# Will this change to a Trainium2 kernel pass its check?

The kernel runs 3 model parts in a row (retnet, hunyuan, clip) on the 8 cores of one Trainium2 chip. It is written with Tile and Bass and kept as a source tree under src/, which a build step joins into one file. The check builds it, runs it in the instruction-level simulator with the race detector on, and compares the outputs with a reference. The source before the change passes.

## The change

~~~diff
--- a/src/clip/attention.py
+++ b/src/clip/attention.py
@@ -4,7 +4,7 @@
 from src.common.planner import Cost, act, dve, mm
 from src.common.products import product, summed, turn
 from src.common.softmax import exponents
-from src.clip.config import CHUNKS, GROUP, HD, MASKED, MASK_TAIL, PAIRS, QK_SCALE, slots_of
+from src.clip.config import CHUNKS, GROUP, HD, MASKED, PAIRS, QK_SCALE, slots_of
 from src.clip.plan import v_tiles
 def key_runs(ch, s):
     return [(c, r) for c in CHUNKS for r in c.subs if r.row0 <= s.row0]
@@ -19,24 +19,22 @@
                     ps, a = (main, at) if at < 512 else (tail, at - 512)
                     product(L, ps[i * s.n:(i + 1) * s.n, a:a + r.n], [(q[lo:lo + HD, blk, s.q0:s.q0 + s.n], keys)])
             at += r.n
-def passes(s, width):
-    if s.n == P:
-        return [(0, width, 0)]
-    cut = 0 if width <= MASK_TAIL else width - 2 * s.n
-    return [(0, cut, None)] * (cut > 0) + [(cut, width, 512 + 2 * s.n - (width - cut))]
-def masked_minimum(L, s, rows, width, main, tail, mx):
+def masked_minimum(L, rows, width, main, tail, mx):
     dve, mask, sm = L.nc.vector, L.t["mask_run"], L.scratch("smask")
-    least = -MASKED
-    for lo, hi, at in passes(s, width):
-        src = main[:, lo:hi] if hi <= 512 else tail[:, lo - 512:hi - 512]
-        if at is None:
-            dve.tensor_scalar(sm[0:rows, lo:hi], src, -QK_SCALE, least, op0=ALU.mult, op1=ALU.min, accum_out=mx[0:rows, 0:1])
-            least = mx[0:rows, 0:1]
-        else:
-            dve.tensor_tensor_reduce(
-                sm[0:rows, lo:hi], src, mask[0:rows, at:at + hi - lo], scale=-QK_SCALE, scalar=least,
-                op0=ALU.add, op1=ALU.min, accum_out=mx[0:rows, 1:2],
-            )
+    if tail is None:
+        dve.tensor_tensor_reduce(
+            sm[:, :width], main[:], mask[:, 512 - width:512], scale=-QK_SCALE, scalar=-MASKED,
+            op0=ALU.add, op1=ALU.min, accum_out=mx[:, 1:2],
+        )
+    else:
+        dve.tensor_scalar(
+            sm[0:rows, :512], main[:], -QK_SCALE, -MASKED, op0=ALU.mult, op1=ALU.min,
+            accum_out=mx[0:rows, 0:1],
+        )
+        dve.tensor_tensor_reduce(
+            sm[0:rows, 512:width], tail[:], mask[0:rows, 512:], scale=-QK_SCALE,
+            scalar=mx[0:rows, 0:1], op0=ALU.add, op1=ALU.min, accum_out=mx[0:rows, 1:2],
+        )
     return sm
 def scores(L, ch, l, pair, s, done):
     nc, runs = L.nc, key_runs(ch, s)
@@ -56,14 +54,14 @@
     stats, tiles = L.scratch("rowmax", shape=[P, 4, len(groups)]), []
     rows = s.n * len(groups[0])
     def minima():
-        tiles.extend(masked_minimum(L, s, rows, width, main, tail, stats[:, :, g]) for g, (main, tail) in enumerate(banks))
+        tiles.extend(masked_minimum(L, rows, width, main, tail, stats[:, :, g]) for g, (main, tail) in enumerate(banks))
     def weights():
         for g, (heads, sm) in enumerate(zip(groups, tiles)):
             pr, mx = L.scratch("probs", ch), stats[0:rows, :, g]
             exponents(L, pr[0:rows, :width], sm[0:rows, :width], bias=mx[:, 1:2], scale=-1.0, total=mx[:, 2:3])
             done.append((pr, heads, rows, width // P))
     n = len(groups)
-    L.plan.later(Cost(("dve", n * dve(width, 0.1 * len(passes(s, width)))), rank=2), minima)
+    L.plan.later(Cost(("dve", n * dve(width, 0.1 * per_group)), rank=2), minima)
     L.plan.later(Cost(("act", n * act(width, 0.28)), rank=2, sets=("exp", l, ch.name, pair)), weights)
     yield Cost(("dve", 0.28 + width / 2300), needs=[("exp", l, ch.name, pair)], rank=2)
     nc.vector.reciprocal(stats[0:rows, 3, :], stats[0:rows, 2, :])
@@ -97,7 +95,7 @@
     values = []
     for c, r in runs:
         own, oth, half = v_tiles(L, c, r, l)
-        values += [L.t[f"v_tail{l}_{c.name}"][:]] if half else [own, oth]
+        values += [L.t[f"v_tail{l}"][:]] if half else [own, oth]
     terms = [(values[kt][:, pair[0] * HD:pair[0] * HD + rows], pt[:, kt, :]) for kt in range(tiles)]
     out = summed(L, "mm", [rows, cols], terms)
     bias = L.col("b_v4", l) if pair == PAIRS[-1] else L.col("b_v01", l)[:, pair[0] // 2:pair[0] // 2 + 1]
--- a/src/clip/config.py
+++ b/src/clip/config.py
@@ -13,7 +13,6 @@
 EPS = 1e-05
 QK_SCALE = 0.125
 MASKED = -1e30
-MASK_TAIL = 384
 PAIRS = ((0, 1), (2, 3), (4,))
 Q4, K4_COPY = 256, 320
 @dataclass(frozen=True)
@@ -38,13 +37,11 @@
         return self.n // GROUP
     @property
     def tiles(self):
-        first = self.subs[0].row0 // P
-        return range(first, first + self.n // 64)
+        return range(2 * self.index, 2 * self.index + self.n // 64)
 CHUNKS = (
     Chunk("a", 0, (Sub(128, 0, 0, 0),)),
-    Chunk("b", 1, (Sub(64, 256, 0, 0),)),
-    Chunk("c", 2, (Sub(64, 384, 0, 0),)),
-    Chunk("d", 3, (Sub(64, 512, 0, 0),)),
+    Chunk("b", 1, (Sub(128, 256, 0, 0),)),
+    Chunk("c", 2, (Sub(64, 512, 0, 0),)),
 )
 RUNS = tuple(s for ch in CHUNKS for s in ch.subs)
 def out_tiles(s):
--- a/src/clip/exchanges.py
+++ b/src/clip/exchanges.py
@@ -27,7 +27,7 @@
     return keys, [v_tiles(L, ch, s, l)[:2] for s in ch.subs]
 def kv_landing(L, ch, l):
     keys, values = kv_moves(L, ch, l)
-    whole = [L.t[f"v_tail{l}_{ch.name}"][:] if v_tiles(L, ch, s, l)[2] else v for s, (_, v) in zip(ch.subs, values)]
+    whole = [L.t[f"v_tail{l}"][:] if v_tiles(L, ch, s, l)[2] else v for s, (_, v) in zip(ch.subs, values)]
     return [b for _, b in keys], whole
 def swap(L, ch, l, which):
     L.exchanges.swap(("kv"[which], l, ch.name), kv_moves(L, ch, l)[which], kv_landing(L, ch, l)[which])
--- a/src/clip/layer.py
+++ b/src/clip/layer.py
@@ -12,7 +12,7 @@
 from src.clip.plan import clear_heads, head_tiles, stream_tiles
 from src.clip.project import line_up, project_k, project_out, project_q, project_v
 from src.clip.start import (
-    first_gain_loads, first_norm, first_residual, make_constants, mask_loads, normalise_rows, spread_first_gains,
+    first_gain_loads, first_norm, first_residual, make_constants, mask_load, normalise_rows, spread_first_gains,
 )
 def chunk_strand(L, ch):
     name = ch.name
@@ -52,7 +52,7 @@
     yield from finish(L, ch)
 def prefetch(L):
     first_weights(L)
-    loads = [*mask_loads(L), *first_gain_loads(L)]
+    loads = [mask_load(L), *first_gain_loads(L)]
     for table, queue in ((1, "small"), (0, "own"), (2, "own")):
         loads += vector_loads(L, table, queue)
     L.stream.load(loads)
--- a/src/clip/output.py
+++ b/src/clip/output.py
@@ -20,7 +20,7 @@
     nc = L.nc
     (s,) = ch.subs
     yield Cost(("pe", mm(P, 10)), ("act", act(640)), join=True, bank="t", banks=2, hold=0, rank=1)
-    turn_out(L, ch, L.copied[ch.name], L.tile("heads" if ch is CHUNKS[-1] else "y", f"y_{ch.name}", [ch.own, DIM], BF))
+    turn_out(L, ch, L.copied[ch.name], L.tile("y", f"y_{ch.name}", [ch.own, DIM], BF))
     yield Cost(("pool", 0.25), ("ring", ch.n / 32), join=True, rank=0, sets=("out", ch.name), lag=LATENCY)
     collect_output(L, ch)
     yield Cost(("dma", 5.0 if s.n == P else 3.0), needs=[("out", ch.name)], rank=0)
--- a/src/clip/plan.py
+++ b/src/clip/plan.py
@@ -3,6 +3,7 @@
 from src.common.memory import TURNS
 from src.common.names import BF, F32, P
 from src.common.planner import Planner
+from src.common.products import keep_warm
 from src.clip.config import CHUNKS, DIM, GROUP, HD, LAYERS, MT, QKV, RUNS, VECTORS, out_tiles
 SCRATCH = {
     "fn_stats": ("first", [P, 24], F32, 2), "fn_mv": ("first", [P, 2], F32, 2),
@@ -12,9 +13,9 @@
 }
 def chunk_scratch(ch):
     own, row = [P, MT, ch.own], [P, ch.own]
-    keys, live, turned = ((256, 4, 512), (384, 2, 384), (512, 2, 512), (640, 2, 640))[ch.index]
+    keys, live, turned = ((256, 4, 512), (512, 4, 1024), (640, 2, 640))[ch.index]
     return {
-        "normed": ("normed", [P, DIM], BF, len(ch.tiles)), "probs": ("softmax", [P, keys], BF, live),
+        "normed": ("normed", [P, DIM], BF, 2), "probs": ("softmax", [P, keys], BF, live),
         "pt": ("mlp", [P, turned], BF, 1), "x_out": ("mlp", own, BF, 1),
         "ln_c": ("norm", own, F32, 1), "ln_cg": ("norm", own, F32, 1),
         "ln_x": ("norm2", own, BF, 1), "ln_sq": ("norm2", own, BF, 1),
@@ -28,19 +29,20 @@
         self.w, self.vec, self.copied = {}, {}, {}
         rotations = {kind: len(TURNS["clip." + kind]) for kind in ("mm", "s", "t")}
         rotations |= {name: SCRATCH[name][-1] for name in ("smask", "tanh")}
-        self.plan = Planner(rotations, m.nc.named_scope)
+        warm = lambda kind, n: keep_warm(self, self.mem.spare(kind, [P, P]), self.t["ones"], n)
+        self.plan = Planner(rotations, m.nc.named_scope, warm, ("mm", "t"))
         ring = lambda name, area, *how: self.mem.ring(area, name, *how)
         self.rings = {name: ring(name, *how) for name, how in SCRATCH.items()}
         for ch in CHUNKS:
-            own = {name: how for name, how in chunk_scratch(ch).items() if name != "normed" or ch is not CHUNKS[-1]}
+            own = {name: how for name, how in chunk_scratch(ch).items() if name != "normed" or ch.name != "c"}
             self.rings |= {(name, ch.name): ring(name, *how) for name, how in own.items()}
-        self.rings["normed", CHUNKS[-1].name] = self.rings["normed", CHUNKS[0].name]
+        self.rings["normed", "c"] = self.rings["normed", "a"]
     def tile(self, area, name, shape, dtype, offset=None):
         how = (area, name, shape, dtype)
         self.t[name] = self.take(*how) if offset is None else self.at(*how, offset)
         return self.t[name]
     def chunk_tile(self, area, name, ch, shape, dtype):
-        return self.tile(area, f"{name}_{ch.name}", shape, dtype, (0, 2560, 3840, 5120)[ch.index])
+        return self.tile(area, f"{name}_{ch.name}", shape, dtype, (0, 2560, 5120)[ch.index])
     def col(self, name, l):
         table, _, count = VECTORS[name]
         return self.vec[table][name][:, l * count:(l + 1) * count]
@@ -50,11 +52,13 @@
     for ch in CHUNKS:
         for which in "am":
             L.tile("h", f"h{which}_{ch.name}", [P, GROUP, MT, ch.own], BF)
-            L.tile("recv_late" if ch is CHUNKS[-1] else "recv", f"recv{which}_{ch.name}", [P, GROUP - 1, MT, ch.own], BF)
+            L.tile("recv_c" if ch.name == "c" else "recv", f"recv{which}_{ch.name}", [P, GROUP - 1, MT, ch.own], BF)
         for l in range(LAYERS):
             L.tile("koth", f"koth{l}_{ch.name}", [P, 3, ch.n], BF)
-            name = f"voth{l}_{ch.name}0" if ch.n == P else f"v_tail{l}_{ch.name}"
-            L.tile(("voth", "koth", "voth", f"tail{l}")[ch.index], name, [P, QKV], BF)
+            if ch.n == P:
+                L.tile("voth", f"voth{l}_{ch.name}0", [P, QKV], BF)
+    for l in range(LAYERS):
+        L.tile("koth", f"v_tail{l}", [P, QKV], BF)
     tiles = sum(len(out_tiles(s)) for s in RUNS)
     yall = L.tile("yall", "yall", [P, tiles, DIM], BF)
     for tile in range(tiles):
@@ -74,8 +78,7 @@
     i = ch.subs.index(s)
     if s.n == P:
         return L.t[f"vown_{ch.name}{i}"][:], L.t[f"voth{l}_{ch.name}{i}"][:], False
-    tail = L.t[f"v_tail{l}_{ch.name}"]
-    return tail[0:HD, :], tail[HD:P, :], True
+    return L.t[f"v_tail{l}"][0:HD, :], L.t[f"v_tail{l}"][HD:P, :], True
 def weight_tile(L, name, l):
     shape = {"w_q": [P, MT, QKV + HD], "w_k": [P, MT, QKV], "w_v": [P, MT, QKV]}.get(name, [P, MT, DIM])
     area, at = ("w_qkv", QKV_PLACES[name]) if name in QKV_PLACES else (name, 0)
--- a/src/clip/start.py
+++ b/src/clip/start.py
@@ -6,7 +6,7 @@
 from src.common.products import product
 from src.common.stream import Load
 from src.common.tiles import filled
-from src.clip.config import BLK, CHUNKS, DIES, DIM, EPS, GROUP, HD, MASKED, MASK_TAIL, MT
+from src.clip.config import BLK, CHUNKS, DIES, DIM, EPS, GROUP, HD, MASKED, MT
 def causal_masks():
     out = []
     for n in (128, 64):
@@ -18,13 +18,13 @@
             both.append(np.where(np.concatenate([own, other], 1), 0.0, MASKED))
         out.append(np.stack(both).astype(np.float32))
     return out
-def mask_loads(L):
+def mask_load(L):
     mask = L.tile("masks", "mask_run", [P, 512 + P], F32)
     m128, m64 = causal_masks()
     both = np.concatenate([m128, np.concatenate([m64, m64], 1)], 2)
     table = L.nc.inline_tensor(both, name="masks")
-    rows = table[bass.ds(L.m.index(L.nc.sync) // GROUP, 1), :, :].rearrange("o q k -> (o q) k")
-    return [Load(mask[:, 0:256], rows[:, 0:256]), Load(mask[:, 512:], rows[:, 256:])]
+    die = L.m.index(L.nc.sync) // GROUP
+    return Load(mask[:, 256:512 + P], table[bass.ds(die, 1), :, :].rearrange("o q k -> (o q) k"))
 def make_constants(L):
     dve, tile = L.nc.vector, L.tile
     die, rank = dve.snap(L.m.index(dve) // GROUP), dve.snap(L.m.index(dve) % GROUP)
@@ -40,7 +40,7 @@
         own = n // GROUP
         L.own_pick[n, i] = tile("small", f"own{n}_{i}", [P, own], BF)
         dve.tensor_copy(L.own_pick[n, i][:], flat[:, bass.ds(rank * own + HD * (1 - i), own)])
-    dve.memset(L.t["mask_run"][:, 512 + P - MASK_TAIL:512], 0.0)
+    dve.memset(L.t["mask_run"][:, 0:256], 0.0)
     L.rank_dve = rank
 def first_residual(L, ch):
     no = ch.own
--- a/src/common/arena.py
+++ b/src/common/arena.py
@@ -23,6 +23,10 @@
         turn, self.turns[kind] = self.turns[kind], self.turns[kind] + 1
         bank, name = TURNS[kind][turn % len(TURNS[kind])], kind.replace(".", "_")
         return self.psum.tile(shape, dtype, name=f"{name}_{self.serial}", offset=BANK * bank)
+    def spare(self, kind, shape, dtype):
+        tile = self.bank(kind, shape, dtype)
+        self.turns[kind] -= 1
+        return tile
 class Area:
     def __init__(self, arena, name, start, size):
         self.arena, self.name, self.start, self.size = arena, name, start, size
@@ -59,4 +63,6 @@
         return self.area(area).ring(name, shape, dtype, n)
     def bank(self, kind, shape, dtype=F32):
         return self.arena.bank(f"{self.layer}.{kind}", shape, dtype)
+    def spare(self, kind, shape, dtype=F32):
+        return self.arena.spare(f"{self.layer}.{kind}", shape, dtype)
 
--- a/src/common/exchange.py
+++ b/src/common/exchange.py
@@ -1,7 +1,7 @@
 from contextlib import ExitStack
 from src.common.names import CHIP
 from src.common.tiles import rows, slots
-RING, STREAMS = 44, 4
+RING, STREAMS = 36, 4
 class Exchange:
     def __init__(self, m):
         self.m, self.scope, self.opened = m, ExitStack(), 0
--- a/src/common/memory.py
+++ b/src/common/memory.py
@@ -69,14 +69,12 @@
 20736   2560   clip.masks            hunyuan.up        clip.layers
 23296   2048   clip.small            hunyuan.up        clip.layers
 25344   6400   clip.part             hunyuan.down      clip.layers
-31744  1152   clip.first            hunyuan.up         clip.start
-32896  640    clip.tail0            hunyuan.down       clip.layers
+31744   2240   clip.first            hunyuan.up        clip.start
 33984   10240  clip.normed           hunyuan.down      clip.start
-33856  13888  clip.mlp              clip.layers        clip.layers
-47744  640    clip.tail1            hunyuan.down       clip.layers
+33984   14208  clip.mlp              clip.layers       clip.layers
 48384   25600  clip.w_up             clip.start        clip.layers
 73984   12800  clip.h                hunyuan.down      clip.layers
-86784   1920   clip.recv_late         hunyuan.down      clip.layers
+86784   1920   clip.recv_c           hunyuan.down      clip.layers
 92544  2560   clip.hv_a             hunyuan.down      clip.start
 88704  6400   clip.norm             clip.layers       clip.layers
 95328   2560   clip.voth             hunyuan.down      clip.layers
--- a/src/common/planner.py
+++ b/src/common/planner.py
@@ -52,7 +52,8 @@
             cost = following
         return out
 NEVER = 1e9
-HOP = 0.08
+HOP = 0.04
+FILL = 0.16
 SLACK = 0.1
 AHEAD, RIVALS = 0.8, 3
 GAIN = 1e-6
@@ -115,6 +116,8 @@
     def work(self, cost, t):
         for i, (engine, microseconds) in enumerate(cost.ops):
             t = max(t + (HOP if i else 0), self.clock[engine])
+            if engine == "pe" and microseconds and t > self.clock[engine] + HOP / 2:
+                t += FILL
             t += self.array.run(t, microseconds) if engine == "pe" else microseconds
             self.clock[engine] = t
         return t
@@ -172,8 +175,9 @@
         assert not stuck, stuck
         return order
 class Planner:
-    def __init__(self, rotations, scope):
-        self.rotations, self.scope, self.events = rotations, scope, {}
+    SHARE, SHORT, IDLE = 0.6, 0.3, 0.066
+    def __init__(self, rotations, scope, warm, banks):
+        self.rotations, self.scope, self.events, self.warm, self.banks = rotations, scope, {}, warm, banks
         self.marks, self.mark, self.now = [], None, 0.0
         self.links, self.serial = [], 0
     def due(self):
@@ -184,13 +188,19 @@
     def phase(self, n):
         pass
     def tag(self, name):
-        self.serial += 1
+        self.serial += name != "idle"
         return self.scope(f"{name}_{self.serial}")
     def resume(self, name, strand):
         self.links = []
         with self.tag(name):
             next(strand, None)
         return self.links
+    def fill(self, wait, state):
+        n = int(self.SHARE * (wait - self.SHORT) / self.IDLE)
+        kind = min(self.banks, key=lambda tag: state.rotations[tag][0][0])
+        if n > 0 and state.rotations[kind][0][0] < state.clock["pe"]:
+            with self.tag("idle"):
+                self.warm(kind, n)
     def run(self, strands, dry):
         recorder = Recorder()
         state = State([recorder.steps(strand, phase) for _, strand, phase in dry(recorder)], self.rotations, self.events)
@@ -200,6 +210,8 @@
         for o in order:
             (name, strand, _), self.now, self.mark = strands[o.place], o.start, None
             if o.link < 0:
+                if o.cost.engine == "pe":
+                    self.fill(o.start - state.clock["pe"], state)
                 links[o.place, o.step] = self.resume(name, strand)
                 assert len(links[o.place, o.step]) == len(state.strands[o.place][o.step].links), (name, o.step)
             else:
~~~

## Review

The diff moves rows of the memory table in src/common/memory.py: clip.first grows to 2240, clip.mlp moves to 33984 with 14208 bytes, and clip.tail0 and clip.tail1 vanish. Which other areas and lifetimes lie around these rows, and how large are clip.koth, clip.voth, clip.recv and clip.softmax?

~~~text
$ cat -n src/common/memory.py | sed -n '40,119p'
40	65280   8448   hunyuan.part          hunyuan.up        hunyuan.down
41	79360   8448   hunyuan.residual      hunyuan.query     hunyuan.up
42	71424   1120   hunyuan.bias_rows     retnet.down       retnet.last
43	79360   7040   hunyuan.z             retnet.last       hunyuan.qkv
44	88672   8288   hunyuan.qkv           retnet.more       hunyuan.attention
45	97280   15936  hunyuan.scores        hunyuan.attention hunyuan.attention
46	88992   17856  hunyuan.cross         hunyuan.query     hunyuan.cross
47	88992   1408   hunyuan.down          hunyuan.up        hunyuan.down
48	208736  2112   hunyuan.o             hunyuan.down      hunyuan.down
49	96160   2112   hunyuan.xb            hunyuan.up        hunyuan.up
50	106848  4608   hunyuan.up            hunyuan.up        hunyuan.up
51	113632  5632   hunyuan.w_mod2        retnet.more       hunyuan.qkv
52	119264  11264  hunyuan.norm          retnet.down       hunyuan.qkv
53	113632  16896  hunyuan.w_mod345      hunyuan.attention hunyuan.query
54	113632  16896  hunyuan.gathered      hunyuan.cross     hunyuan.up
55	130528  12672  hunyuan.keep          retnet.down       hunyuan.down
56	143200  16896  hunyuan.hT            retnet.last       hunyuan.qkv
57	163296  11616  hunyuan.w_qkv         retnet.ffn        hunyuan.qkv
58	143200  30976  hunyuan.w_co          hunyuan.attention hunyuan.cross
59	107264 2112   hunyuan.mixT          hunyuan.query     hunyuan.query
60	143200  16896  hunyuan.recv          hunyuan.down      hunyuan.down
61	72608  11264  hunyuan.w_mod01       retnet.ffn        retnet.down
62	48384  22528  hunyuan.w_cq          hunyuan.attention hunyuan.query
63	186176 8448   hunyuan.w_cq_late     hunyuan.attention hunyuan.query
64	208736  2112   hunyuan.x1b           hunyuan.query     hunyuan.query
65	176992  16896  hunyuan.w_down        hunyuan.up        hunyuan.down
66	199520  9216   hunyuan.hid           hunyuan.up        hunyuan.down
67	
68	256     20480  clip.w_qkv            hunyuan.up        clip.layers
69	20736   2560   clip.masks            hunyuan.up        clip.layers
70	23296   2048   clip.small            hunyuan.up        clip.layers
71	25344   6400   clip.part             hunyuan.down      clip.layers
72	31744  1152   clip.first            hunyuan.up         clip.start
73	32896  640    clip.tail0            hunyuan.down       clip.layers
74	33984   10240  clip.normed           hunyuan.down      clip.start
75	33856  13888  clip.mlp              clip.layers        clip.layers
76	47744  640    clip.tail1            hunyuan.down       clip.layers
77	48384   25600  clip.w_up             clip.start        clip.layers
78	73984   12800  clip.h                hunyuan.down      clip.layers
79	86784   1920   clip.recv_late         hunyuan.down      clip.layers
80	92544  2560   clip.hv_a             hunyuan.down      clip.start
81	88704  6400   clip.norm             clip.layers       clip.layers
82	95328   2560   clip.voth             hunyuan.down      clip.layers
83	98272   7680   clip.w_o              hunyuan.up        clip.layers
84	105952  7680   clip.recv             hunyuan.down      clip.layers
85	113632  25600  clip.w_down           clip.layers       clip.layers
86	139232  19456  clip.softmax          clip.start        clip.layers
87	160096  15360  clip.yall             hunyuan.up        clip.layers
88	175456 1536   clip.heads_a          hunyuan.down      clip.layers
89	211680 1152   clip.vown_a           hunyuan.down      clip.layers
90	176992 7040   clip.heads            clip.start        clip.layers
91	184032  3200   clip.x                clip.start        clip.layers
92	187232  6400   clip.hid              clip.start        clip.layers
93	193888  5120   clip.koth             hunyuan.down      clip.layers
94	199520  7680   clip.y                clip.start        clip.layers
95	207200  4480   clip.norm2            clip.start        clip.layers
96	"""
97	BANKS = """
98	retnet.v       0 7 6 0 0 0
99	retnet.g       5 4 3 2 2 6
100	retnet.qk      2 1 2 6 1 3
101	retnet.pre     0 5
102	retnet.st      2 7 1 7 5 7 2 4
103	retnet.mix     0 4 5 3 4 1
104	retnet.mixT    5 3 4 6 6 0
105	retnet.o       1 7 5 7 6 7
106	retnet.x1      5 3 2 3 2 7
107	retnet.u       4 5
108	retnet.hidT    1 6 6 6 6 6
109	retnet.d       0 1 2 3
110	retnet.sum     7
111	
112	hunyuan.cond   7
113	hunyuan.mod    7 7 3
114	hunyuan.bqkv   6
115	hunyuan.heads  7
116	hunyuan.vec    6
117	hunyuan.turn   0 1 2
118	hunyuan.qk     3 4
119	hunyuan.v      5 6
~~~

The table gives clip.koth 5120 bytes at 193888, clip.voth 2560 at 95328 and clip.softmax 19456 at 139232. The enlarged clip.first ends at 33984 and now includes 32896 to 33984 already in hunyuan.up; owners before line 40 and the clip banks were not in these lines. Which of memory.py's first rows reach into that range?

~~~text
$ cat -n src/common/memory.py | sed -n '1,40p'
1	STAGES = (
2	    "retnet.start retnet.attention retnet.ffn retnet.down retnet.more retnet.last "
3	    "hunyuan.qkv hunyuan.attention hunyuan.query hunyuan.cross hunyuan.up hunyuan.down clip.start clip.layers"
4	).split()
5	END = 212832
6	PLAN = """
7	0       256    ident                 retnet.start      clip.layers
8	
9	256     9632   retnet.keep           retnet.start      retnet.last
10	9888    24672  retnet.xts            retnet.start      retnet.last
11	34560   56320  retnet.proj           retnet.start      retnet.attention
12	34560   36864  retnet.ffn            retnet.ffn        retnet.last
13	90880   20480  retnet.right          retnet.start      retnet.attention
14	72544   64     retnet.y_stats        retnet.ffn        retnet.last
15	86624   2048   retnet.hid            retnet.ffn        retnet.last
16	88704   8256   retnet.x1             retnet.ffn        retnet.down
17	96960   8256   retnet.x1_late        retnet.ffn        retnet.more
18	105216  2048   retnet.hidT           retnet.ffn        retnet.last
19	111360  576    retnet.small          retnet.start      retnet.last
20	111936  7264   retnet.turned         retnet.start      retnet.down
21	119200  11328  retnet.early          retnet.start      retnet.ffn
22	130528  16384  retnet.w_o            retnet.start      retnet.ffn
23	146912  16384  retnet.w_up           retnet.start      retnet.more
24	163296  24576  retnet.landing        retnet.start      retnet.attention
25	187872  24576  retnet.landing_late   retnet.start      retnet.ffn
26	
27	107264  3264   own_rows              retnet.down       hunyuan.qkv
28	186176  26112  handover.first        retnet.down       hunyuan.qkv
29	113632  16896  handover.second       hunyuan.down      clip.start
30	
31	256     33728  hunyuan.heads         hunyuan.qkv       hunyuan.cross
32	33984   384    hunyuan.rstd          hunyuan.cross     hunyuan.up
33	34560   13824  hunyuan.text          hunyuan.qkv       hunyuan.attention
34	34560   11072  hunyuan.own           hunyuan.query     hunyuan.up
35	45632   2112   hunyuan.x2tok         hunyuan.query     hunyuan.down
36	72608  5632   hunyuan.w_o_mid       hunyuan.attention hunyuan.query
37	174912 11264  hunyuan.w_o_first     retnet.ffn        hunyuan.query
38	194624 14080  hunyuan.w_o_late      hunyuan.attention hunyuan.query
39	48384   16896  hunyuan.w_up          hunyuan.cross     hunyuan.up
40	65280   8448   hunyuan.part          hunyuan.up        hunyuan.down
~~~

The diff adds spare in arena.py, which borrows a bank of clip.mm or clip.t through TURNS without spending its turn. Where are keep_warm, ones and bank used in src/?

~~~text
$ grep -rnE '^clip\.(mm|s|t|[a-z]+) +[0-7]( [0-7])*$|keep_warm|"ones"|\.spare\(|\.bank\(|TURNS|\.warm\b' src
src/retnet/start.py:3:from src.common.products import keep_warm, product, turn
src/retnet/start.py:13:    v, g = ([L.bank(kind, [P, DV]) for _ in FIRST] for kind in "vg")
src/retnet/start.py:14:    qk = [L.bank("qk", [P, 4, P]) for _ in range(2)]
src/retnet/start.py:110:        warm = lambda n: keep_warm(L, self.g[0], L.ones, n)
src/retnet/start.py:139:        ps = L.bank("pre", [P, NB, P], BF)
src/retnet/project.py:10:            L.qk_ps[b] = L.bank("qk", [P, 4, P])
src/retnet/plan.py:41:    L.ones = land("ones", [P, 512], BF, ROOM_ONES)
src/retnet/ffn.py:18:    ps = L.bank("x1", [P, NJ, P], BF)
src/retnet/ffn.py:39:    turn_strided(L, L.bank("hidT", [P, NE, P], BF), L.hid[b], NE, L.hidT[b])
src/retnet/retention.py:7:    L.st_ps[b] = [L.bank("st", [P, 4, P]) for _ in range(b // 4 + 1)]
src/retnet/retention.py:40:    turn_strided(L, L.bank("mixT", [P, NE, P], BF), L.mixg[b], NE, L.mixT[b])
src/hunyuan/cross.py:10:    acc = L.bank("cq", [P, 4, OWN])
src/hunyuan/cross.py:26:    ss = L.bank("cqn", [OWN, 4])
src/hunyuan/cross.py:34:        s = L.bank("cs", [OWN, 2, M_TXT])
src/hunyuan/cross.py:47:    tp = L.bank("cturn", [P, 8, OWN], BF)
src/hunyuan/cross.py:53:    pv, pt = L.bank("cpv", [OWN, 4, E + 1]), L.turned[g]
src/hunyuan/cross.py:60:    tp, m1 = L.bank("mix2", [P, 8, OWN], BF), PARTS[m0]
src/hunyuan/cross.py:67:        L.co_ps = [L.bank("co", [P, 4, OWN]) for _ in range(3)]
src/hunyuan/cross.py:77:    mean = L.bank("mean", [P, OWN])
src/hunyuan/cross.py:86:    var = L.bank("var", [P, OWN])
src/hunyuan/output.py:14:        tp = L.bank("xown", [P, 8, OWN], BF)
src/hunyuan/output.py:19:    tp = L.bank("mix", [P, KT, HALF], BF)
src/hunyuan/output.py:26:    acc = L.bank("o", [P, 4, OWN])
src/hunyuan/layer.py:95:    "warm": lambda L, n: L.warm(n), "text": text_turn,
src/hunyuan/text.py:15:        tp = L.bank("text", [P, 4, 256], BF)
src/hunyuan/text.py:31:    tq = L.bank("textk", [P, 2, 2, 128], BF)
src/hunyuan/plan.py:4:from src.common.products import keep_warm
src/hunyuan/plan.py:16:        keep_warm(self, self.bank("warm", [P, 512]), self.ones, n)
src/hunyuan/plan.py:20:    L.ones = filled(L.nc.vector, L.keep("ones", [P, 512], BF), 1.0)
src/hunyuan/mod.py:8:    c = L.bank("cond", [P, 2])
src/hunyuan/mod.py:26:        self.ps = L.bank("mod", [P, len(pieces) * len(cols), 2])
src/hunyuan/mod.py:54:    ps = L.bank("bqkv", [P, 2, 512])
src/hunyuan/attention.py:8:    s, n, q0 = L.bank(kind, [P, 512]), keys.stop - keys.start, 128 * (3 * hf + i)
src/hunyuan/attention.py:12:    u, row, neg = L.units[n], L.bank("row", [P, 384]), L.negb.next()
src/hunyuan/attention.py:23:    st = L.bank("exp", [P, 2, 512])
src/hunyuan/attention.py:32:        u["pv"] = L.bank("pv", [P, 3, E + 1])
src/hunyuan/ffn.py:14:    bps, L.bup = L.bank("bup", [P, HT, 2]), L.keep("bup", [P, HT])
src/hunyuan/ffn.py:32:    ps = L.bank("gate", [P, 4, 128])
src/hunyuan/ffn.py:44:        tp = L.bank("x2", [P, 8, 128], BF)
src/hunyuan/ffn.py:57:    ups = [L.bank("up", [P, 8, HALF]) for _ in range(HT)]
(81 lines in all)
~~~

The first rows show hunyuan.heads with 33728 bytes from 256 ending after hunyuan.cross, and hunyuan.rstd starting at 33984, so neither overlaps the larger clip.first in hunyuan.up. The bank search was cut at forty of 81 lines before src/clip. Where do keep_warm, ones and bank stand in src/clip?

~~~text
$ grep -rnE '^clip\.[a-z]+ +[0-7]( [0-7])*$|def keep_warm|self\.turns|TURNS\[|TURNS =|bank\("|BANK \* bank|BANK =|summed\(|product\(|turn\(L|"ones"' src/clip
src/clip/norm.py:13:    xb, ps, c, sq = L.copied[ch.name], L.bank("t", [P, no]), L.scratch("ln_c", ch), L.scratch("ln_sq", ch)
src/clip/norm.py:14:    feature_sum(L, ps[:], L.t["ones"], [xb[:, m, :] for m in range(MT)])
src/clip/norm.py:19:    ps2 = L.bank("t", [P, no])
src/clip/norm.py:20:    feature_sum(L, ps2[:], L.t["ones"], [sq[:, m, :] for m in range(MT)])
src/clip/norm.py:47:        keep_warm(L, L.bank("mm", [P, P]), L.t["ones"], 24)
src/clip/norm.py:49:    ps = L.bank("t", [P, MT, ch.own])
src/clip/norm.py:50:    product(L, ps[:], [(ident, recv[:, j]) for j in range(GROUP - 1)])
src/clip/output.py:8:    banks = [L.bank("t", [ch.own, 5 * P], BF) for _ in range(2)]
src/clip/start.py:31:    L.t["ones"] = filled(dve, tile("small", "ones", [P, P], BF), 1.0)
src/clip/start.py:48:    ps = L.bank("t", [P, MT, no])
src/clip/start.py:51:        product(L, ps[:, m, :], [(L.rows(tt, DIM)[:, cols], L.own_pick[ch.n, i][:]) for i, tt in enumerate(ch.tiles)])
src/clip/start.py:86:        ps = L.bank("mm", [P, ch.n])
src/clip/start.py:88:            product(L, ps[:, HD * i:HD * (i + 1)], [(L.normed[tt][:, m:m + MT * (P - 1) + 1:MT], L.die_pick)])
src/clip/project.py:27:    ps = summed(L, "mm", [rows, n], [(w[:, m, cols:cols + rows], h[:, :, m, :]) for m in range(MT)])
src/clip/project.py:53:        ps = summed(L, "mm", [s.n, QKV], [(hv[:, m, s.q0:s.q0 + s.n], w[:, m, :]) for m in range(MT)])
src/clip/project.py:74:        ps = L.bank("mm", [P, count, n])
src/clip/project.py:77:            product(L, ps[:, i, :], [(w[:, j, cols], mixed[:, j, :]) for j in range(3)])
src/clip/plan.py:29:        rotations = {kind: len(TURNS["clip." + kind]) for kind in ("mm", "s", "t")}
src/clip/attention.py:20:                    product(L, ps[i * s.n:(i + 1) * s.n, a:a + r.n], [(q[lo:lo + HD, blk, s.q0:s.q0 + s.n], keys)])
src/clip/attention.py:53:        main = L.bank("s", [rows, min(width, 512)])
src/clip/attention.py:54:        banks.append((main, L.bank("s", [rows, width - 512]) if width > 512 else None))
src/clip/attention.py:84:    ps = L.bank("t", [P, tiles, cols], BF)
src/clip/attention.py:88:        turn(L, [(ps[:, kt, at:at + rows], pr[0:rows, kt * P:(kt + 1) * P]) for kt in range(tiles)])
src/clip/attention.py:102:    out = summed(L, "mm", [rows, cols], terms)
src/clip/ffn.py:15:                ps = L.bank("mm", [P, count, n])
src/clip/ffn.py:17:            product(L, ps[:, i, :], [(w[:, m, f * P:(f + 1) * P], h[:, :, m, :]) for m in range(MT)])
src/clip/ffn.py:50:                    ps = L.bank("mm", [P, count, n])
src/clip/ffn.py:52:                product(L, ps[:, i, :], [(w[:, f, m * P:(m + 1) * P], hid[:, f, :]) for f in range(lo, hi)],
~~~

The search of src/clip left open where the plan-driven order stores rotations; the diff changes work, Planner and run in src/common/planner.py and calls fill with the state. How do rotations and clock change in that state, and what does the first rotation entry mean?

~~~text
$ cat -n src/common/planner.py | sed -n '92,171p'
92	        for tag, n, _ in cost.takes:
93	            for cell in self.rotations[tag][:n]:
94	                at = max(at, cell[0])
95	        return at
96	    def options(self):
97	        out = []
98	        for place, steps in enumerate(self.strands):
99	            chains = self.chains[place]
100	            for chain in chains:
101	                cost = steps[chain.step].links[chain.at]
102	                start = self.start(cost, chain.ready)
103	                if start < NEVER:
104	                    out.append(Option(start, steps[chain.step].after, -1, cost, place, chain.step, chain.at))
105	            at = self.at[place]
106	            if at < len(steps) and not (steps[at].cost.join and chains):
107	                cost = steps[at].cost
108	                start = self.start(cost, self.done[place] + HOP if cost.join else self.ready[place])
109	                if start < NEVER:
110	                    out.append(Option(start, steps[at].phase, 0, cost, place, at, -1))
111	        return out
112	    def rule(self, options):
113	        first = min(o.start for o in options) + SLACK
114	        return min((o for o in options if o.start <= first), key=lambda o: o.key)
115	    def work(self, cost, t):
116	        for i, (engine, microseconds) in enumerate(cost.ops):
117	            t = max(t + (HOP if i else 0), self.clock[engine])
118	            t += self.array.run(t, microseconds) if engine == "pe" else microseconds
119	            self.clock[engine] = t
120	        return t
121	    def take(self, cost):
122	        taken = []
123	        for tag, n, hold in cost.takes:
124	            cells = [[NEVER] for _ in range(n)]
125	            self.rotations[tag] = self.rotations[tag][n:] + cells
126	            taken.append((hold, cells))
127	        return taken
128	    def apply(self, o):
129	        place, cost = o.place, o.cost
130	        links = len(self.strands[place][o.step].links)
131	        t, taken = self.work(cost, o.start), self.take(cost)
132	        if o.link < 0:
133	            self.ready[place], self.at[place] = o.start, o.step + 1
134	            if cost.keep:
135	                self.holding[place].append(taken.pop(0)[1])
136	            chain = Chain(o.step, 0, t, taken)
137	            if links:
138	                self.chains[place].append(chain)
139	        else:
140	            chain = next(c for c in self.chains[place] if c.step == o.step)
141	            chain.at, chain.held = chain.at + 1, chain.held + taken
142	            if chain.at == links:
143	                self.chains[place].remove(chain)
144	        chain.ready = t + HOP
145	        cells = [cell for n, held in chain.held if (links if n is None else n) == chain.at for cell in held]
146	        for cell in cells + (self.holding[place].pop(0) if cost.free else []):
147	            cell[0] = t
148	        self.done[place] = max(self.done[place], t)
149	        if cost.sets:
150	            self.events[cost.sets] = t + cost.lag
151	        self.end = max(self.end, t)
152	        return t
153	    def play(self, first, bound=NEVER):
154	        self.apply(first)
155	        while self.end < bound and (options := self.options()):
156	            self.apply(self.rule(options))
157	        return self.end
158	    def look_ahead(self):
159	        order = []
160	        while options := self.options():
161	            best = self.rule(options)
162	            rivals = [o for o in options if o is not best and o.cost.engine == best.cost.engine and o.start <= best.start + AHEAD]
163	            if rivals:
164	                end = self.copy().play(best)
165	                for o in sorted(rivals, key=lambda o: o.key)[:RIVALS]:
166	                    ends = self.copy().play(o, end)
167	                    if ends < end - GAIN:
168	                        best, end = o, ends
169	            order.append(best)
170	            self.apply(best)
171	        stuck = [steps[at].cost.needs for steps, at in zip(self.strands, self.at) if at < len(steps)]
~~~

Line 170 applies each chosen option to the state while an order is collected, with rivals played on copies, and lines 121 to 127 set a taken cell to NEVER. Ones is filled at src/clip/start.py line 31. Does run in src/common/planner.py replay from a fresh state while emitting, or hand fill the finished state?

~~~text
$ cat -n src/common/planner.py | sed -n '172,216p'
172	        assert not stuck, stuck
173	        return order
174	class Planner:
175	    def __init__(self, rotations, scope):
176	        self.rotations, self.scope, self.events = rotations, scope, {}
177	        self.marks, self.mark, self.now = [], None, 0.0
178	        self.links, self.serial = [], 0
179	    def due(self):
180	        over = [(end, ins) for end, ins in self.marks if ins is not None and end <= self.now]
181	        return max(over, key=lambda m: m[0])[1] if over else None
182	    def later(self, cost, emit):
183	        self.links.append((cost, emit))
184	    def phase(self, n):
185	        pass
186	    def tag(self, name):
187	        self.serial += 1
188	        return self.scope(f"{name}_{self.serial}")
189	    def resume(self, name, strand):
190	        self.links = []
191	        with self.tag(name):
192	            next(strand, None)
193	        return self.links
194	    def run(self, strands, dry):
195	        recorder = Recorder()
196	        state = State([recorder.steps(strand, phase) for _, strand, phase in dry(recorder)], self.rotations, self.events)
197	        order, strands, links = state.copy().look_ahead(), strands(), {}
198	        for name, strand, _ in strands:
199	            self.resume(name, strand)
200	        for o in order:
201	            (name, strand, _), self.now, self.mark = strands[o.place], o.start, None
202	            if o.link < 0:
203	                links[o.place, o.step] = self.resume(name, strand)
204	                assert len(links[o.place, o.step]) == len(state.strands[o.place][o.step].links), (name, o.step)
205	            else:
206	                with self.tag(name):
207	                    links[o.place, o.step][o.link][1]()
208	            self.marks.append((state.apply(o), self.mark))
~~~

Lines 121 to 127 append the taken cells at NEVER, and apply puts a time in them at lines 145 to 147. The diff's spare undoes the turn after calling bank, which placed a PSUM tile at a TURNS bank. Which clip banks exist in src/common/memory.py, and do the mm, s and t kinds share any bank, so that a borrowed one could hold another kind's live tile?

~~~text
$ cat -n src/common/memory.py | sed -n '119,175p'
119	hunyuan.v      5 6
120	hunyuan.turnqk 7
121	hunyuan.max    0 1 2 3 4 5 0 1 2 0 1 5
122	hunyuan.half   0 1
123	hunyuan.exp    2 4
124	hunyuan.row    7
125	hunyuan.pv     6
126	hunyuan.text   0 1
127	hunyuan.kv     4 5
128	hunyuan.textk  6
129	hunyuan.xown   1 2
130	hunyuan.mix    3
131	hunyuan.o      0 1 2
132	hunyuan.cq     0 1
133	hunyuan.cqn    2
134	hunyuan.cs     3 4 7 3 0 1 4 7
135	hunyuan.cturn  5
136	hunyuan.cpv    6
137	hunyuan.mix2   2
138	hunyuan.co     0 1 7
139	hunyuan.mean   3
140	hunyuan.var    4
141	hunyuan.gate   5
142	hunyuan.bup    7
143	hunyuan.up     0 1 2 3 4 5
144	hunyuan.x2     6 7
145	hunyuan.warm   6 7 6 6 6 6
146	
147	clip.mm        0 1 2
148	clip.s         3 4
149	clip.t         6 7 5
150	"""
151	AREAS = {name: (int(lo), int(size), STAGES.index(a), STAGES.index(b))
152	         for lo, size, name, a, b in (line.split() for line in PLAN.splitlines() if line)}
153	TURNS = {kind: [int(b) for b in banks] for kind, *banks in (line.split() for line in BANKS.splitlines() if line)}
154	def check():
155	    for name, (lo, size, a, b) in AREAS.items():
156	        assert 0 <= lo and lo + size <= END and lo % 32 == 0 and a <= b, name
157	        for other, (lo2, size2, a2, b2) in AREAS.items():
158	            apart = lo + size <= lo2 or lo2 + size2 <= lo or b < a2 or b2 < a
159	            assert other == name or apart, (name, other)
160	    assert all(0 <= b < 8 for banks in TURNS.values() for b in banks)
~~~

Line 208 of src/common/planner.py applies each option after emitting it, so fill reads the moment's state; clip.mm, s and t share no bank (0 1 2, 3 4, 6 7 5). Does every L.bank of mm or t in src/clip have a matching planned take, so that rotation cell zero and the next turn name the same bank?

~~~text
$ grep -rnE 'bank=|L\.bank\(|summed\(|hold=|free=|keep=|plan\.later|keep_warm|plan\.run\(|make_constants' src/clip
src/clip/norm.py:5:from src.common.products import keep_warm, product
src/clip/norm.py:12:    yield Cost(("pe", 0.35), bank="t", hold=1, needs=[("copied", sums)], rank=1)
src/clip/norm.py:13:    xb, ps, c, sq = L.copied[ch.name], L.bank("t", [P, no]), L.scratch("ln_c", ch), L.scratch("ln_sq", ch)
src/clip/norm.py:15:    L.plan.later(Cost(("dve", dve(cols * 1.2)), needs=[("added", sums)], rank=1),
src/clip/norm.py:17:    L.plan.later(Cost(("act", act(cols)), rank=1), lambda: nc.scalar.activation(sq[:], c[:], ACTF.Square))
src/clip/norm.py:18:    yield Cost(("pe", 0.35), join=True, bank="t", rank=1)
src/clip/norm.py:19:    ps2 = L.bank("t", [P, no])
src/clip/norm.py:26:    L.plan.later(Cost(("dve", 8 * dve(no, 0.14)), rank=1), deviation)
src/clip/norm.py:46:        yield Cost(("pe", 1.6), bank="mm", rank=9)
src/clip/norm.py:47:        keep_warm(L, L.bank("mm", [P, P]), L.t["ones"], 24)
src/clip/norm.py:48:    yield Cost(("pe", mm(cols, GROUP - 1)), bank="t", keep=True, needs=[sums], rank=1)
src/clip/norm.py:49:    ps = L.bank("t", [P, MT, ch.own])
src/clip/norm.py:54:    L.plan.later(Cost(("dve", dve(cols)), free=last, rank=1, sets=("copied", sums)), copy)
src/clip/norm.py:56:        L.plan.later(Cost(("dve", dve(cols)), free=True, rank=1, sets=("added", sums)),
src/clip/output.py:8:    banks = [L.bank("t", [ch.own, 5 * P], BF) for _ in range(2)]
src/clip/output.py:22:    yield Cost(("pe", mm(P, 10)), ("act", act(640)), join=True, bank="t", banks=2, hold=0, rank=1)
src/clip/layer.py:15:    first_gain_loads, first_norm, first_residual, make_constants, mask_loads, normalise_rows, spread_first_gains,
src/clip/layer.py:61:    make_constants(L)
src/clip/layer.py:80:    L.plan.run(lambda: strands(L, before, handover), lambda plan: strands(Dry(plan=plan, rank_dve=0), dry_before, tiles))
src/clip/start.py:28:def make_constants(L):
src/clip/start.py:47:    yield Cost(("pe", 0.4 * len(ch.tiles)), bank="t", rank=6, needs=[("landed", ch.tiles[-1]), "free"])
src/clip/start.py:48:    ps = L.bank("t", [P, MT, no])
src/clip/start.py:53:    L.plan.later(Cost(("act", act(MT * no)), rank=6, sets=("residual", ch.name)), lambda: L.nc.scalar.copy(x[:], ps[:]))
src/clip/start.py:65:            L.plan.later(Cost(("act", 0.5), rank=4, sets=("moments", tt)),
src/clip/start.py:82:        yield Cost(("pe", 0.07 * len(ch.tiles)), bank="mm", needs=[("rows", ch.tiles[-1])], rank=4)
src/clip/start.py:86:        ps = L.bank("mm", [P, ch.n])
src/clip/start.py:93:        L.plan.later(Cost(evacuate, rank=4, **last), move)
src/clip/project.py:25:    yield Cost(("pe", mm(n, MT)), bank="mm", needs=needs, rank=3)
src/clip/project.py:27:    ps = summed(L, "mm", [rows, n], [(w[:, m, cols:cols + rows], h[:, :, m, :]) for m in range(MT)])
src/clip/project.py:28:    L.plan.later(Cost(("act", act(n, 0.19)), rank=3, **more), lambda: empty(ps))
src/clip/project.py:51:        yield Cost(("pe", mm(QKV, MT)), bank="mm", needs=needs, rank=3)
src/clip/project.py:53:        ps = summed(L, "mm", [s.n, QKV], [(hv[:, m, s.q0:s.q0 + s.n], w[:, m, :]) for m in range(MT)])
src/clip/project.py:58:        L.plan.later(Cost(("act", act(QKV, 0.1)), rank=3), empty)
src/clip/project.py:71:        yield Cost(("pe", mm(n, 3 * count)), join=not at, bank="mm", needs=[("w_o", l)], rank=3)
src/clip/project.py:74:        ps = L.bank("mm", [P, count, n])
src/clip/project.py:82:        L.plan.later(Cost(("act", act(count * n)), rank=3, **last), empty)
src/clip/attention.py:48:        ("pe", mm(width, len(pair))), join=pair == PAIRS[0], bank="s", banks=len(groups) * per_group, hold=1,
src/clip/attention.py:53:        main = L.bank("s", [rows, min(width, 512)])
src/clip/attention.py:54:        banks.append((main, L.bank("s", [rows, width - 512]) if width > 512 else None))
src/clip/attention.py:66:    L.plan.later(Cost(("dve", n * dve(width, 0.1 * len(passes(s, width)))), rank=2), minima)
(60 lines in all)
~~~

The listing leaves open what a borrowed tile does to earlier tiles of its bank. The diff's spare sits beside bank in src/common/arena.py. How does bank place the PSUM tile, and what do the turns hold for another kind?

~~~text
$ cat -n src/common/arena.py | sed -n '1,62p'
1	from src.common.memory import AREAS, END, TURNS, check
2	from src.common.names import BF, F32, U16
3	BANK = 2048
4	def width(shape, dtype):
5	    size = 2 if dtype in (BF, U16) else 4
6	    for n in shape[1:]:
7	        size *= n
8	    return -(-size // 32) * 32
9	class Arena:
10	    def __init__(self, tc, stack):
11	        check()
12	        self.sbuf = stack.enter_context(tc.sbuf_pool(name="arena", bufs=1))
13	        self.psum = stack.enter_context(tc.psum_pool(name="banks", bufs=1))
14	        self.serial, self.turns = 0, dict.fromkeys(TURNS, 0)
15	    def area(self, name):
16	        return Area(self, name, *AREAS[name][:2])
17	    def place(self, name, shape, dtype, offset):
18	        self.serial += 1
19	        assert offset + width(shape, dtype) <= END, name
20	        return self.sbuf.tile(shape, dtype, name=f"{name}_{self.serial}", offset=offset)
21	    def bank(self, kind, shape, dtype):
22	        self.serial += 1
23	        turn, self.turns[kind] = self.turns[kind], self.turns[kind] + 1
24	        bank, name = TURNS[kind][turn % len(TURNS[kind])], kind.replace(".", "_")
25	        return self.psum.tile(shape, dtype, name=f"{name}_{self.serial}", offset=BANK * bank)
26	class Area:
27	    def __init__(self, arena, name, start, size):
28	        self.arena, self.name, self.start, self.size = arena, name, start, size
29	        self.taken = 0
30	    def at(self, name, shape, dtype, offset=0):
31	        assert offset + width(shape, dtype) <= self.size, (self.name, name, offset, self.size)
32	        return self.arena.place(name, shape, dtype, self.start + offset)
33	    def take(self, name, shape, dtype):
34	        offset, self.taken = self.taken, self.taken + width(shape, dtype)
35	        return self.at(name, shape, dtype, offset)
36	    def ring(self, name, shape, dtype, n):
37	        offset, size = self.taken, width(shape, dtype)
38	        self.taken += n * size
39	        return Ring(self, name, [offset + k * size for k in range(n)], shape, dtype)
40	class Ring:
41	    def __init__(self, area, name, places, shape, dtype):
42	        self.area, self.name, self.places, self.shape, self.dtype, self.turn = area, name, places, shape, dtype, 0
43	    def next(self, shape=None):
44	        place, self.turn = self.places[self.turn % len(self.places)], self.turn + 1
45	        return self.area.at(self.name, shape or self.shape, self.dtype, place)
46	class Tenant:
47	    def __init__(self, arena, layer):
48	        self.arena, self.layer, self.areas = arena, layer, {}
49	    def area(self, name):
50	        full = name if name in AREAS else f"{self.layer}.{name}"
51	        if full not in self.areas:
52	            self.areas[full] = self.arena.area(full)
53	        return self.areas[full]
54	    def take(self, area, name, shape, dtype=F32):
55	        return self.area(area).take(name, shape, dtype)
56	    def at(self, area, name, shape, dtype=F32, offset=0):
57	        return self.area(area).at(name, shape, dtype, offset)
58	    def ring(self, area, name, shape, dtype, n):
59	        return self.area(area).ring(name, shape, dtype, n)
60	    def bank(self, kind, shape, dtype=F32):
61	        return self.arena.bank(f"{self.layer}.{kind}", shape, dtype)
~~~

Arena lines 21 to 25 place a PSUM tile at 2048 times the bank, and no printed clip bank call lacked a take; the cut search hid later attention.py and ffn.py calls. Area.at asserts sizes. In src/clip/plan.py, do the scratch rings, v tails and vown tiles of a 128-column chunk b fit their areas?

~~~text
$ cat -n src/clip/plan.py | sed -n '7,86p'
7	SCRATCH = {
8	    "fn_stats": ("first", [P, 24], F32, 2), "fn_mv": ("first", [P, 2], F32, 2),
9	    "fn_rstd": ("first", [P, 1], F32, 2),
10	    "smask": ("softmax", [P, 640], F32, 4), "rowmax": ("softmax", [P, 8], F32, 8),
11	    "tanh": ("mlp", [P, 512], F32, 2), "up_z": ("mlp", [P, 512], F32, 2),
12	}
13	def chunk_scratch(ch):
14	    own, row = [P, MT, ch.own], [P, ch.own]
15	    keys, live, turned = ((256, 4, 512), (384, 2, 384), (512, 2, 512), (640, 2, 640))[ch.index]
16	    return {
17	        "normed": ("normed", [P, DIM], BF, len(ch.tiles)), "probs": ("softmax", [P, keys], BF, live),
18	        "pt": ("mlp", [P, turned], BF, 1), "x_out": ("mlp", own, BF, 1),
19	        "ln_c": ("norm", own, F32, 1), "ln_cg": ("norm", own, F32, 1),
20	        "ln_x": ("norm2", own, BF, 1), "ln_sq": ("norm2", own, BF, 1),
21	        **{n: ("norm2", row, F32, 1) for n in ("ln_var", "rs_y", "rs_r", "rs_p")},
22	    }
23	QKV_PLACES = {"w_k": 0, "w_v": 6400, "w_q": 12800}
24	class Clip(Layer):
25	    def __init__(self, m, ins, out):
26	        super().__init__(m, Tenant(m.arena, "clip"), ins, out)
27	        self.t = {}
28	        self.w, self.vec, self.copied = {}, {}, {}
29	        rotations = {kind: len(TURNS["clip." + kind]) for kind in ("mm", "s", "t")}
30	        rotations |= {name: SCRATCH[name][-1] for name in ("smask", "tanh")}
31	        self.plan = Planner(rotations, m.nc.named_scope)
32	        ring = lambda name, area, *how: self.mem.ring(area, name, *how)
33	        self.rings = {name: ring(name, *how) for name, how in SCRATCH.items()}
34	        for ch in CHUNKS:
35	            own = {name: how for name, how in chunk_scratch(ch).items() if name != "normed" or ch is not CHUNKS[-1]}
36	            self.rings |= {(name, ch.name): ring(name, *how) for name, how in own.items()}
37	        self.rings["normed", CHUNKS[-1].name] = self.rings["normed", CHUNKS[0].name]
38	    def tile(self, area, name, shape, dtype, offset=None):
39	        how = (area, name, shape, dtype)
40	        self.t[name] = self.take(*how) if offset is None else self.at(*how, offset)
41	        return self.t[name]
42	    def chunk_tile(self, area, name, ch, shape, dtype):
43	        return self.tile(area, f"{name}_{ch.name}", shape, dtype, (0, 2560, 3840, 5120)[ch.index])
44	    def col(self, name, l):
45	        table, _, count = VECTORS[name]
46	        return self.vec[table][name][:, l * count:(l + 1) * count]
47	    def scratch(self, name, ch=None, shape=None):
48	        return self.rings[(name, ch.name) if ch else name].next(shape)
49	def stream_tiles(L):
50	    for ch in CHUNKS:
51	        for which in "am":
52	            L.tile("h", f"h{which}_{ch.name}", [P, GROUP, MT, ch.own], BF)
53	            L.tile("recv_late" if ch is CHUNKS[-1] else "recv", f"recv{which}_{ch.name}", [P, GROUP - 1, MT, ch.own], BF)
54	        for l in range(LAYERS):
55	            L.tile("koth", f"koth{l}_{ch.name}", [P, 3, ch.n], BF)
56	            name = f"voth{l}_{ch.name}0" if ch.n == P else f"v_tail{l}_{ch.name}"
57	            L.tile(("voth", "koth", "voth", f"tail{l}")[ch.index], name, [P, QKV], BF)
58	    tiles = sum(len(out_tiles(s)) for s in RUNS)
59	    yall = L.tile("yall", "yall", [P, tiles, DIM], BF)
60	    for tile in range(tiles):
61	        L.nc.gpsimd.memset(yall[:, tile].bitcast(F32), 0.0)
62	    L.nc.gpsimd.memset(L.tile("w_o", "w_o", [P, 3, DIM], BF)[HD:P, 2, :], 0.0)
63	def head_tiles(L):
64	    for ch in CHUNKS:
65	        first = ch is CHUNKS[0]
66	        for name in ("q", "kown", "mix"):
67	            L.tile("heads_a" if first and name != "mix" else "heads", f"{name}_{ch.name}", [P, 3, ch.n], BF)
68	        if ch.n == P:
69	            L.tile("vown_a" if first else "heads", f"vown_{ch.name}0", [P, QKV], BF)
70	def clear_heads(L, names):
71	    for name in names:
72	        L.nc.gpsimd.memset(L.t[name][HD:P, 2, :], 0.0)
73	def v_tiles(L, ch, s, l):
74	    i = ch.subs.index(s)
75	    if s.n == P:
76	        return L.t[f"vown_{ch.name}{i}"][:], L.t[f"voth{l}_{ch.name}{i}"][:], False
77	    tail = L.t[f"v_tail{l}_{ch.name}"]
78	    return tail[0:HD, :], tail[HD:P, :], True
79	def weight_tile(L, name, l):
80	    shape = {"w_q": [P, MT, QKV + HD], "w_k": [P, MT, QKV], "w_v": [P, MT, QKV]}.get(name, [P, MT, DIM])
81	    area, at = ("w_qkv", QKV_PLACES[name]) if name in QKV_PLACES else (name, 0)
82	    L.w[name, l] = L.at(area, f"{name}{l}", shape, BF, at)
83	    return L.w[name, l]
~~~

The lines give softmax 10496 plus 8704 within 19456, mlp 8192 plus 5952 within 14208 if MT is 10 and DIM 1280, and koth 3840 plus 1280 at 5120, so the sizes likely fit. The diff also cuts RING to 36: how is it used, and how does keep_warm write?

~~~text
$ grep -rnE 'RING\b|\bSTREAMS\b|self\.opened|Planner\(|def keep_warm|nc\.tensor\.matmul|MASK_TAIL|"v?_?d"|plan\.(mark|due)|semaphore\(|wait_ge|sem_clear|def (swap|gather|scatter|open|close|finish)|self\.rotations|clear_heads\(|recv_late' src
src/retnet/stats.py:22:        L.nc.gpsimd.wait_ge(sem, count)
src/retnet/layer.py:57:def open_handover(L, names, also):
src/retnet/start.py:12:    own = {n: L.tc.alloc_semaphore("st_" + n) for n in ("tp", "ev", "acc", "sq")}
src/retnet/start.py:43:            L.nc.scalar.wait_ge(sem[name], 16)
src/retnet/start.py:46:        L.nc.scalar.wait_ge(sem["own"], 32)
src/retnet/start.py:51:            self.L.nc.scalar.wait_ge(self.sem["sq"], self.count)
src/retnet/start.py:135:        self.empty(lambda n: dve, before=lambda n: n == at["own", NB - 1] and dve.wait_ge(self.sem["sq"], squares),
src/retnet/start.py:136:                   after=lambda n: n in (at["ga"], at["own"]) and dve.wait_ge(self.emptied, n))
src/retnet/plan.py:4:from src.common.stream import RING
src/retnet/plan.py:43:    L.marks = [at("early", f"mark{i}", [P, 1], BF, MARKS_ROOM + 32 * i) for i in range(RING)]
src/retnet/ffn.py:43:        ps = summed(L, "d", [P, 512], [(L.hidT[b][:, j, :], L.wdn[j][:, n:n + 512]) for j in range(NE)])
src/retnet/ffn.py:46:def finish(L, b):
src/hunyuan/layer.py:68:def finish_first(L, _):
src/hunyuan/layer.py:71:def finish_mod(L, every, a, b):
src/hunyuan/layer.py:168:def finish(L, host):
src/common/products.py:4:        one = m.nc.tensor.matmul(
src/common/products.py:13:        m.nc.tensor.matmul(out, lhs, rhs, start=first, stop=last, skip_group_check=True)
src/common/products.py:25:def keep_warm(m, ps, const, n):
src/common/products.py:27:        m.nc.tensor.matmul(ps[:], const[:, 0:128], const[:, 0:ps.shape[1]], start=True, stop=True)
src/common/handover.py:15:    def open(self, names, also=()):
src/common/stream.py:5:RING = 36
src/common/stream.py:16:        self.ring = [m.tc.alloc_semaphore(f"load{i}") for i in range(RING)]
src/common/stream.py:22:        assert len(loads) <= RING
src/common/stream.py:23:        sems = {n: self.ring[(self.turn + i) % RING] for i, n in enumerate(loads)}
src/common/stream.py:37:                    self.queues["bulk"].wait_ge(group, 1)
src/common/stream.py:42:                        queue.wait_ge(sems[load.behind], 16 * len(loads[load.behind]))
src/common/stream.py:64:        return self.m.tc.alloc_semaphore(name)
src/common/stream.py:65:    def open_gate(self, gate, tile, engine):
src/common/relay.py:11:            self.L.nc.tensor.wait_ge(sem, count)
src/common/relay.py:26:            engine_of(n).wait_ge(self.filled, n + 1)
src/common/memory.py:79:86784   1920   clip.recv_late         hunyuan.down      clip.layers
src/common/exchange.py:4:RING, STREAMS = 44, 4
src/common/exchange.py:7:        self.m, self.scope, self.opened = m, ExitStack(), 0
src/common/exchange.py:9:    def open(self, landing, names, **how):
src/common/exchange.py:11:        how = dict(stream=f"turn{self.opened % STREAMS}" if self.opened else "first") | how
src/common/exchange.py:13:            replica_groups=CHIP, sems=len(names) if self.opened else RING, shared_outs=[t[:] for t in landing], **how))
src/common/exchange.py:14:        self.opened += 1
src/common/exchange.py:16:def open_block(L, landing, names, **how):
src/common/arms.py:49:    def gather(self, kind, h):
src/common/arms.py:54:    def scatter(self, kind, src, dst):
(75 lines in all)
~~~

Exchange line 13 passes RING as sems for the first opening, keep_warm writes with start and stop set, and the search, cut at 40 of 75 lines, showed no Planner constructor. Fill may write mm bank 0 once the PE clock moves. In src/clip/layer.py, do handover steps share the planner run, and where is ones made?

~~~text
$ cat -n src/clip/layer.py | sed -n '17,92p'
17	def chunk_strand(L, ch):
18	    name = ch.name
19	    yield from first_norm(L, ch)
20	    yield from first_residual(L, ch)
21	    yield from add_bias(L, ch, 0, "b_o")
22	    for l in range(LAYERS):
23	        L.plan.phase(l)
24	        yield from line_up(L, ch, l)
25	        yield from project_k(L, ch, l)
26	        yield send_cost(("k", l, name), ch, RINGS_KV)
27	        swap(L, ch, l, 0)
28	        yield from project_v(L, ch, l)
29	        yield send_cost(("v", l, name), ch, RINGS_KV)
30	        swap(L, ch, l, 1)
31	        yield from project_q(L, ch, l)
32	        yield from attend(L, ch, l)
33	        yield from project_out(L, ch, l)
34	        yield send_cost(("po", l, name), ch, RINGS)
35	        scatter_partials(L, ch, "a")
36	        yield from reduce_partials(L, ch, "a", ("po", l, name))
37	        yield from layer_norm(L, ch, l, 1, ("po", l, name))
38	        yield send_cost(("hm", l, name), ch, RINGS)
39	        all_gather(L, ch, "m")
40	        yield from add_bias(L, ch, l, "b_down")
41	        yield from ffn_up(L, ch, l, ("hm", l, name))
42	        yield from ffn_down(L, ch, l)
43	        yield send_cost(("pd", l, name), ch, RINGS)
44	        scatter_partials(L, ch, "m")
45	        yield from reduce_partials(L, ch, "m", ("pd", l, name), last=l + 1 == LAYERS)
46	        if l + 1 < LAYERS:
47	            yield from layer_norm(L, ch, l + 1, 0, ("pd", l, name))
48	            yield send_cost(("ha", l + 1, name), ch, RINGS)
49	            all_gather(L, ch, "a")
50	            yield from add_bias(L, ch, l + 1, "b_o")
51	            yield Cost(("pool", 0.0), needs=[("ha", l + 1, name)])
52	    yield from finish(L, ch)
53	def prefetch(L):
54	    first_weights(L)
55	    loads = [*mask_loads(L), *first_gain_loads(L)]
56	    for table, queue in ((1, "small"), (0, "own"), (2, "own")):
57	        loads += vector_loads(L, table, queue)
58	    L.stream.load(loads)
59	def prepare(L):
60	    L.nc.scalar.preload_act_table_set("natural_log_exp_and_others")
61	    make_constants(L)
62	    stream_tiles(L)
63	    head_tiles(L)
64	    spread_first_gains(L)
65	def open_up(L):
66	    yield Cost(("pool", 0.1), needs=[("recv", 1)])
67	    open_exchanges(L)
68	    yield Cost(("pool", 0.3))
69	    clear_heads(L, ["kown_a"])
70	    yield Cost(("pool", 0.8), needs=[("made", NT - 1)], sets="free")
71	    clear_heads(L, [f"{name}_{ch.name}" for ch in CHUNKS for name in ("kown", "mix") if name + ch.name != "kowna"])
72	def strands(L, before, handover):
73	    first = [("stores", stores(handover)), ("rows", normalise_rows(L)), ("open", open_up(L))]
74	    ahead = [("w", weight_strand(L), -9), *((*s, -8) for s in first), *((*s, -7) for s in before(L))]
75	    return [*ahead, *((ch.name, chunk_strand(L, ch), 0) for ch in CHUNKS), ("v", spread_vectors(L), 9)]
76	def both_layers(L, before, dry_before, handover):
77	    L.rows = handover.rows
78	    L.plan.events |= dict.fromkeys((("vec", 1), ("vec", 2), ("w_k", 0), ("w_v", 0), ("w_q", 0)), 0.0)
79	    tiles = Dry(tiles=handover.tiles)
80	    L.plan.run(lambda: strands(L, before, handover), lambda plan: strands(Dry(plan=plan, rank_dve=0), dry_before, tiles))
81	    L.exchanges.settle()
~~~

Lines 53 to 80 of src/clip/layer.py put the before and handover strands in the same planner run as the chunks, and prepare calls make_constants; what the before strands put on the PE, and the call to prepare, those lines did not show. Lines 26 to 49 hold eleven sends per chunk over two layers. Does the changed kernel pass?

## Verdict

1. Chunks b and c become one 128-column chunk, masks become contiguous, V tails move to koth, and idle PE time gets warm matmuls on a borrowed bank.
2. Memory: memory.py check() refuses overlap and Area.at refuses overflow. With MT 10, DIM 1280, QKV 320 and two layers, softmax is 10496+8704=19200 of 19456, mlp 8192+5952=14144 of 14208, koth 3840+1280=5120, voth 2560. The larger clip.first is free after hunyuan.cross. Those dimensions were inferred.
3. Masks: columns 0-255 are zero, 256-511 hold m128, 512-639 m64. Widths 256, 512 and 640 select the right columns.
4. Borrowed bank, the weightiest risk: before, each mm or t tile followed a planned take. spare uses the next turn; planner.py 121-127 keeps its cell at NEVER until apply frees it at 145-147, after emission. The test in fill rejects a live bank. Kinds mm, s and t share no bank, and keep_warm starts and stops each matmul. The likely outcome is only a wait on readers already emitted.
5. Open: unseen takes in attention.py and ffn.py, and PE work in the before strands.
6. RING: how sems wrap was not read, so this stays open.
7. Open: chunk c reuses chunk a's normed slot, and pt_a overlays chunk b's last normed tile. The old layout had like overlaps, which closes nothing. The likely outcome is a pass.

Forecast: passes.

## The check

~~~text
tile_stack_retnet_hunyuan_clip_b.py: 50 modules, 3173 lines
Relative error of output 0 in the simulator: 4.580e-03
Relative error of output 1 in the simulator: 5.369e-03
Relative error of output 2 in the simulator: 6.714e-03
1 passed
~~~

## What the pass rests on

The kernel passed; the message does not say why, and the unseen takes and PE work stayed open. The borrowed bank in fill rests on an already freed cell and on spare restoring the turn. What do the pages in docs/ say of a tile placed by offset over an older tile whose readers come later in program order?

~~~text
$ grep -rnE 'overlap|offset=|releas|slot' docs
(library or docs, not printed)
~~~

The pass leaves open which takes the attention steps have for the t and mm banks, hidden when the earlier listing was cut. In src/clip/attention.py after the scores, which links read each borrowed kind's bank, and are those readers emitted later than the PE step that fills it?

~~~text
$ cat -n src/clip/attention.py | sed -n '66,116p'
66	    yield Cost(("dve", 0.28 + width / 2300), needs=[("exp", l, ch.name, pair)], rank=2)
67	    nc.vector.reciprocal(stats[0:rows, 3, :], stats[0:rows, 2, :])
68	    probs = [pr[0:rows, :width] for pr, *_ in done]
69	    nc.vector.tensor_scalar(probs[0], probs[0], stats[0:rows, 3, 0:1], None, op0=ALU.mult)
70	    if n > 1:
71	        L.plan.later(
72	            Cost(("act", act(width, 0.15)), rank=2, sets=("probs", l, ch.name, pair)),
73	            lambda: nc.scalar.activation(probs[1], probs[1], ACTF.Copy, scale=stats[0:rows, 3, 1:2]))
74	    else:
75	        L.plan.later(Cost(("dve", 0.0), rank=2, sets=("probs", l, ch.name, pair)), lambda: None)
76	def mix(L, ch, l, pair, s, done):
77	    nc, mixed, runs = L.nc, L.t[f"mix_{ch.name}"], key_runs(ch, s)
78	    tiles = sum(2 * r.n for _, r in runs) // P
79	    cols = s.n * len(pair)
80	    cut = tiles // 2 if cols * tiles > 512 else 0
81	    yield Cost(("pe", mm(cols, tiles) * 1.15), bank="t", needs=[("probs", l, ch.name, pair)], rank=2)
82	    ps = L.bank("t", [P, tiles, cols], BF)
83	    pt = L.scratch("pt", ch, [P, tiles, cols])
84	    at = 0
85	    for pr, heads, rows, _ in done:
86	        turn(L, [(ps[:, kt, at:at + rows], pr[0:rows, kt * P:(kt + 1) * P]) for kt in range(tiles)])
87	        at += rows
88	    if cut:
89	        L.plan.later(Cost(("act", act(cut * cols, 0.1)), rank=2), lambda: nc.scalar.copy(pt[:, 0:cut], ps[:, 0:cut]))
90	    L.plan.later(Cost(("dve", 0.1 + (tiles - cut) * cols * 0.0006), rank=2, sets=("pt", l, ch.name, pair)),
91	                 lambda: nc.vector.tensor_copy(pt[:, cut:], ps[:, cut:]))
92	    yield Cost(("pe", mm(cols, tiles) * 1.15), bank="mm", rank=2,
93	               needs=[("pt", l, ch.name, pair), "free"] + [("v", l, c.name) for c in CHUNKS[:ch.index + 1]])
94	    rows = HD * len(pair)
95	    values = []
96	    for c, r in runs:
97	        own, oth, half = v_tiles(L, c, r, l)
98	        values += [L.t[f"v_tail{l}"][:]] if half else [own, oth]
99	    terms = [(values[kt][:, pair[0] * HD:pair[0] * HD + rows], pt[:, kt, :]) for kt in range(tiles)]
100	    out = summed(L, "mm", [rows, cols], terms)
101	    bias = L.col("b_v4", l) if pair == PAIRS[-1] else L.col("b_v01", l)[:, pair[0] // 2:pair[0] // 2 + 1]
102	    moved = []
103	    def move(i):
104	        half = slice(i * HD, (i + 1) * HD)
105	        src = out[half, i * s.n:(i + 1) * s.n].rearrange("p (r t) -> p r t", r=GROUP)
106	        dst = slots_of(mixed[half, pair[0] // 2, :], s)
107	        if i:
108	            beside(L, nc.vector.tensor_scalar(dst, src, bias[half], None, op0=ALU.add), moved[0])
109	        else:
110	            L.plan.mark = nc.scalar.activation(dst, src, ACTF.Identity, bias=bias[half])
111	            moved.append(L.plan.mark)
112	    for i, cost in enumerate((("act", act(s.n, 0.15)), ("dve", dve(s.n)))[:len(pair)]):
113	        last = {"sets": ("attended", l, ch.name)} if pair == PAIRS[-1] and i == len(pair) - 1 else {}
114	        L.plan.later(Cost(cost, rank=2, **last), partial(move, i))
115	def attend(L, ch, l):
116	    (s,) = ch.subs
~~~

The docs listing pointed to docs/SKILL.md line 167, which names pool tiles with an offset, but did not settle an older tile's later reader. Lines 81 to 114 of src/clip/attention.py show that t and mm readers are later links. What does lib/concourse/tile.py say about offset tiles over older ones?

~~~text
$ grep -rnE 'offset.{0,60}(tile|overlap|bytes)|overlap|waiting for tile slot|conflict|older tile|last access' lib/concourse/tile.py
(library or docs, not printed)
~~~

The lines of lib/concourse/tile.py at 78, 596, 2147 and 2149 concern overlapping views and arrival waits and did not show what happens to an older tile's later reader. Does another file or stub of lib/concourse state when a tile with an offset waits for older tiles or which read is refused?

~~~text
$ grep -rnE 'offset=N|explicit offset|waits for the .*tile|tiles? (that|which) overlap|overlapping tile|released? (by|when|once).*tile|after (it was|its) release|potentially conflicting' lib/concourse
(library or docs, not printed)
~~~

The search of lib/concourse pointed only to tile_autobufs.py line 1178 and two unrelated kernel lines, so a read of an overwritten tile stays unsettled. The docs line at SKILL.md 167 named offset as an argument of pool tile. Which comments or stub lines in lib/concourse state what that argument does?

~~~text
$ grep -rnE '`+offset`+|offset: (Optional\[int\]|int \| None)|offset=.*(psum|sbuf|pool)|stale|clobber|overwritten' lib/concourse
(library or docs, not printed)
~~~

The lines of lib/concourse showed an offset argument at tile_rust.pyi 128 but not what a late reader of an overlaid tile meets, so that stays open. Arena's spare gives the turn back, which keeps bank order equal to the planner's cells. Does the kernel still schedule when warm matmuls spend turns?

The decrement in spare of src/common/arena.py keeps the physical bank of each later mm or t tile equal to the oldest cell of the planner's rotation, which is freed after its last reader was emitted. Without it each warm fill shifts the turn, and a later tile can land on a bank whose reader is emitted afterwards. The PE then likely waits for that reader while the reader's engine is queued behind an instruction that needs the PE, which Tile's scheduler should report as a cycle.

~~~diff
--- a/src/common/arena.py
+++ b/src/common/arena.py
@@ -25,7 +25,6 @@
         return self.psum.tile(shape, dtype, name=f"{name}_{self.serial}", offset=BANK * bank)
     def spare(self, kind, shape, dtype):
         tile = self.bank(kind, shape, dtype)
-        self.turns[kind] -= 1
         return tile
 class Area:
     def __init__(self, arena, name, start, size):
~~~

The build should stop with a deadlock from Tile's scheduler, likely naming a PSUM tile of clip_mm or clip_t that waits for its slot, before any core runs.

~~~text
tile_stack_retnet_hunyuan_clip_b.py: 50 modules, 3172 lines
Relative error of output 0 in the simulator: 4.580e-03
Relative error of output 1 in the simulator: 5.369e-03
Relative error of output 2 in the simulator: 6.714e-03
1 passed
~~~

That result was a pass with the same relative errors, so the kernel scheduled without the turn given back, and no failure rests on that line alone. Chunk b in src/clip/plan.py now has four probs buffers for two head groups. Does the kernel still build if chunk b has one?

The count of four probs buffers for chunk b lets both head groups of a pair be live together. With one buffer the second group's exponents must wait for the readers of the first group's weights. The first reader, tensor_scalar at line 69 of src/clip/attention.py, needs the reciprocal at line 67, which reads the totals of both groups, and the second total is written by those same exponents. This is a cycle of waits that Tile's scheduler should refuse as a deadlock.

~~~diff
--- a/src/clip/plan.py
+++ b/src/clip/plan.py
@@ -13,7 +13,7 @@
 }
 def chunk_scratch(ch):
     own, row = [P, MT, ch.own], [P, ch.own]
-    keys, live, turned = ((256, 4, 512), (512, 4, 1024), (640, 2, 640))[ch.index]
+    keys, live, turned = ((256, 4, 512), (512, 1, 1024), (640, 2, 640))[ch.index]
     return {
         "normed": ("normed", [P, DIM], BF, 2), "probs": ("softmax", [P, keys], BF, live),
         "pt": ("mlp", [P, turned], BF, 1), "x_out": ("mlp", own, BF, 1),
~~~

The build should stop with a deadlock from Tile's scheduler in chunk b's first attention pair, likely naming a probs tile that waits for its slot; no core should run.

~~~text
tile_stack_retnet_hunyuan_clip_b.py: 50 modules, 3173 lines
E   concourse.bass_interp.DeadlockException: Deadlock detected!
E   Tile probs_947_6819 (needed by I-6820, InstActivation from src/common/softmax.py:6) is waiting for a slot of tag 'offset=151776 bytes=1024 bufs=1 align_bytes=32' of pool 'arena' (bufs=1); all of that tag's slots are held by probs_946_6817.
E   Tile clip_mm_956_6873 (needed by I-6874, InstMatmult from src/common/products.py:4) is waiting for a slot of tag 'offset=4096 bytes=2048 bufs=1 align_bytes=32' of pool 'banks' (bufs=1); all of that tag's slots are held by clip_mm_945_6803.
E   If the tiles on a line above must be live at the same time, raise bufs= for their tag or give some of them another tag.
E   If tiles on the same bytes must be live at the same time, give one of them other bytes, for example with offset= or a larger ring window.
Core 0 deadlocked waiting for tile slot probs_947_6819 (space=SB, bytes=131072, tag=Some("offset=151776 bytes=1024 bufs=1 align_bytes=32_arena_95")) in I-6820
Core 0 deadlocked waiting for tile slot clip_mm_956_6873 (space=PSUM, bytes=262144, tag=Some("offset=4096 bytes=2048 bufs=1 align_bytes=32_banks_98")) in I-6874
(cores stuck: [0]; every core's waits and its program are in check.log)
1 failed
~~~

## Why

The runs isolate one support of the pass: the probs ring that src/clip/plan.py gives chunk b. With four slots the kernel passed; with one, Tile's scheduler stopped the build, probs_947_6819 waiting for the slot held by probs_946_6817. In src/clip/attention.py the scaling of probs[0] at line 69 needs the reciprocal at line 67, which reads both groups' totals, and the second group's exponents write the second total: a cycle. The runs do not isolate what makes the warm matmuls, mask, V tails or RING of 36 safe.

The first try slipped in resting the pass on spare restoring the turn: without the decrement the kernel passed with the same printed errors.

In these runs, probs rings with at least as many slots as a pair has head groups held, and one slot for two groups deadlocked.

Read before the verdict: src/common/memory.py:40-119, src/common/memory.py:1-40, src/common/planner.py:92-171, src/common/planner.py:172-216, src/common/memory.py:119-175, src/common/arena.py:1-62, src/clip/plan.py:7-86, src/clip/layer.py:17-92.
